# Will this change to a Trainium2 kernel pass its check?

The kernel runs 3 model parts in a row (pythia410, gru, glmedge) on the 8 cores of one Trainium2 chip. It is written with Tile and Bass and kept as a source tree under src/, which a build step joins into one file. The check builds it, runs it in the instruction-level simulator with the race detector on, and compares the outputs with a reference. The source before the change passes.

## The change

~~~diff
--- /dev/null
+++ b/src/common/exchange.py
@@ -0,0 +1,16 @@
+class Channel:
+    def __init__(self, tc, lanes, name, depth=2):
+        self.pool, self.depth, self.k = lanes.pool, depth, 0
+        self.arrive = [tc.alloc_semaphore(f"{name}_arrive{i}") for i in range(depth)]
+        self.sent = [tc.alloc_semaphore(f"{name}_sent{i}") for i in range(depth)]
+    def gather(self, dst, src, pattern, *after):
+        return self._send(dst, src, dict(repeat=pattern), after)
+    def swap(self, dst, src, pattern, *after):
+        return self._send(dst, src, dict(rearrange=pattern), after)
+    def _send(self, dst, src, how, after):
+        g, (turn, i) = self.pool.eng, divmod(self.k, self.depth)
+        self.k += 1
+        self.pool.wait(*after)
+        ins = g.remote_dma_broadcast_einops(dst, src, remote_sem=self.arrive[i], local_sem=self.sent[i], **how)
+        return (self.arrive[i], 16 * (turn + 1)), (self.sent[i], g.remote_dma_broadcast_local_sem_inc * (turn + 1))
+
--- /dev/null
+++ b/src/common/lanes.py
@@ -0,0 +1,18 @@
+class Lane:
+    def __init__(self, tc, eng, name):
+        self.eng, self.sem, self.n, self.seen = eng, tc.alloc_semaphore(f"lane_{name}"), 0, {}
+    def mark(self, ins):
+        ins.then_inc(self.sem, 1)
+        self.n += 1
+        return self.sem, self.n
+    def wait(self, *marks):
+        for sem, n in filter(None, marks):
+            if self.seen.get(sem.num, 0) < n:
+                self.eng.wait_ge(sem, n)
+                self.seen[sem.num] = n
+class Lanes:
+    def __init__(self, tc):
+        nc = tc.nc
+        self.pe, self.act, self.dve = Lane(tc, nc.tensor, "pe"), Lane(tc, nc.scalar, "act"), Lane(tc, nc.vector, "dve")
+        self.pool, self.sp = Lane(tc, nc.gpsimd, "pool"), Lane(tc, nc.sync, "sp")
+
--- a/src/gru/layer.py
+++ b/src/gru/layer.py
@@ -1,4 +1,8 @@
+from types import SimpleNamespace
 from src.common.base import ACT, ALL, ALU, BF16, F32, P, PSUM, bass, gather, identity, rsqrt
+from src.common.exchange import Channel
+from src.common.lanes import Lanes
+from src.gru import steps
 N, KT = 512, 8
 def spec():
     n = "gru_"
@@ -38,12 +42,6 @@
         nc.sync.dma_start(out=x[:], in_=odd.rearrange("k p t -> p k t"))
         xm = cp.tile([P, N], BF16, name="xm")
         nc.sync.dma_start(out=xm[:], in_=odd[bass.ds(pid, 1)].rearrange("k p t -> (k p) t"))
-        drive = cp.tile([P, 3, N], F32, name="drive")
-        for g in range(3):
-            ps = mp.tile([P, 512], F32, name="ps", tag="mm")
-            for k in range(KT):
-                nc.tensor.matmul(ps[:], win[:, k, g, :], x[:, k, :], start=(k == 0), stop=(k == KT - 1))
-            nc.vector.tensor_scalar(drive[:, g, :], ps[:], col[:, 20 + g:21 + g], None, op0=ALU.add)
         h0 = cp.tile([64, 9, P], BF16, name="h0")
         nc.sync.dma_start(out=h0[:, 0:8, :], in_=i["h0"].rearrange("b (k p) -> b k p", p=P))
         nc.sync.dma_start(out=h0[:, 8, :], in_=i["h0"][:, bass.ds(pid * P, P)])
@@ -54,31 +52,22 @@
         nc.vector.tensor_copy(hT[:, 0], tps[:, 0:8])
         state = cp.tile([P, 64], F32, name="state")
         nc.vector.tensor_copy(state[:], tps[:, 8, :])
-        mine = cp.tile([P, 8, 64], BF16, name="mine")
-        for s in range(8):
-            ps = mp.tile([P, 3, 64], F32, name="rec", tag="mm")
-            for g in range(3):
-                for k in range(KT):
-                    nc.tensor.matmul(ps[:, g, :], wbk[:, k, g, :], hT[:, s, k, :], start=(k == 0), stop=(k == KT - 1))
-            ss = slice(s * 64, (s + 1) * 64)
-            a = wp.tile([P, 2, 64], F32, name="a")
-            nc.vector.tensor_tensor(a[:], ps[:, 0:2, :], drive[:, 0:2, ss], op=ALU.add)
-            th = wp.tile([P, 2, 64], F32, name="th")
-            nc.scalar.activation(th[:], a[:], ACT.Tanh, scale=0.5)
-            rb = wp.tile([P, 64], F32, name="rb")
-            nc.vector.scalar_tensor_tensor(rb[:], th[:, 0, :], 1.0, ps[:, 2, :], op0=ALU.add, op1=ALU.mult)
-            nn = wp.tile([P, 64], F32, name="nn")
-            nc.vector.scalar_tensor_tensor(nn[:], rb[:], 0.5, drive[:, 2, ss], op0=ALU.mult, op1=ALU.add)
-            nt = wp.tile([P, 64], F32, name="nt")
-            nc.scalar.activation(nt[:], nn[:], ACT.Tanh)
-            df = wp.tile([P, 64], F32, name="df")
-            nc.vector.tensor_tensor(df[:], state[:], nt[:], op=ALU.subtract)
-            zd = wp.tile([P, 64], F32, name="zd")
-            nc.vector.scalar_tensor_tensor(zd[:], th[:, 1, :], 1.0, df[:], op0=ALU.add, op1=ALU.mult)
-            nc.vector.scalar_tensor_tensor(state[:], zd[:], 0.5, nt[:], op0=ALU.mult, op1=ALU.add)
-            nc.vector.tensor_copy(mine[:, s, :], state[:])
-            every = gather(tc, f"g1s{s}", mine[:, s, :], (P, 64))
-            nc.sync.dma_start(out=hT[:, s + 1], in_=every.rearrange("k p t -> p k t"))
+        m = SimpleNamespace(x=x, win=win, wbk=wbk, ones=ones, hT=hT, state=state)
+        m.brow = cp.tile([1, 3, P], BF16, name="brow")
+        for g in range(3):
+            nc.sync.dma_start(out=m.brow[:, g, :], in_=i["b_in"].rearrange("(o c) -> o c", o=1)[:, bass.ds(pid * P + g * 1024, P)])
+        for k, w in (("th", 2), ("rb", 1), ("nt", 1), ("z", 1), ("u", 1), ("v", 1), ("w", 1)):
+            setattr(m, k, cp.tile([P, w * 64], F32, name=f"m_{k}"))
+        m.mine = cp.tile([P, 2, 64], BF16, name="m_mine")
+        m.banks = [tp.tile([P, 512], F32, name=f"bank{k}", tag="tps") for k in range(2)]
+        m.bank_free, m.sent, m.x_in, m.state_in, m.th_free = [None, None], [None, None], None, None, None
+        with tc.tile_critical(name="gru_steps"):
+            L = Lanes(tc)
+            X = Channel(tc, L, "state")
+            for s in range(8):
+                steps.step(L, X, m, s)
+            L.pe.wait(m.state_in)
+            L.pool.wait(*m.sent)
         ps = mp.tile([P, 512], F32, name="po", tag="mm")
         for k in range(KT):
             nc.tensor.matmul(ps[:].rearrange("p (s t) -> p s t", t=64), wo[:, k, :], hT[:, 1:9, k, :], start=(k == 0), stop=(k == KT - 1))
--- /dev/null
+++ b/src/gru/steps.py
@@ -0,0 +1,37 @@
+from src.common.base import ACT, ALU
+KT, B = 8, 64
+def step(L, X, m, s):
+    pe, act, dve = L.pe, L.act, L.dve
+    bank = m.banks[s % 2]
+    r, z, nd, nb = (bank[:, a * B:(a + 1) * B] for a in range(4))
+    nc, ss = pe.eng, slice(s * B, (s + 1) * B)
+    pe.wait(m.x_in, m.bank_free[s % 2])
+    for g, out in enumerate((r, z, nd)):
+        nc.matmul(out, m.brow[0:1, g, :], m.ones[0:1, 0:B], start=(g == 0), stop=False)
+        for k in range(KT):
+            nc.matmul(out, m.win[:, k, g, :], m.x[:, k, ss], start=False, stop=False)
+    pe.wait(m.state_in)
+    for g, out in ((0, r), (1, z), (2, nb)):
+        for k in range(KT):
+            ins = nc.matmul(out, m.wbk[:, k, g, :], m.hT[:, s, k, :], start=False, stop=(g == 2 and k == KT - 1))
+    done = pe.mark(ins)
+    act.wait(done, m.th_free)
+    t = act.mark(act.eng.activation(m.th[:], bank[:, 0:2 * B], ACT.Tanh, scale=0.5))
+    dve.wait(t, done)
+    a = dve.mark(dve.eng.scalar_tensor_tensor(m.rb[:], m.th[:, 0:B], 1.0, nb, op0=ALU.add, op1=ALU.mult))
+    dve.wait(a)
+    a = dve.mark(dve.eng.scalar_tensor_tensor(m.rb[:], m.rb[:], 0.5, nd, op0=ALU.mult, op1=ALU.add))
+    m.bank_free[s % 2] = a
+    act.wait(a)
+    n = act.mark(act.eng.activation(m.nt[:], m.rb[:], ACT.Tanh))
+    zz = dve.mark(dve.eng.tensor_scalar(m.z[:], m.th[:, B:2 * B], 0.5, 0.5, op0=ALU.mult, op1=ALU.add))
+    dve.wait(zz)
+    m.th_free = dve.mark(dve.eng.tensor_scalar(m.u[:], m.z[:], -1.0, 1.0, op0=ALU.mult, op1=ALU.add))
+    v = dve.mark(dve.eng.tensor_tensor(m.v[:], m.z[:], m.state[:], op=ALU.mult))
+    dve.wait(n, m.th_free)
+    w = dve.mark(dve.eng.tensor_tensor(m.w[:], m.nt[:], m.u[:], op=ALU.mult))
+    dve.wait(w, v, m.sent[s % 2])
+    out = dve.mark(dve.eng.tensor_tensor(m.mine[:, s % 2, :], m.w[:], m.v[:], op=ALU.add))
+    dve.mark(dve.eng.tensor_tensor(m.state[:], m.w[:], m.v[:], op=ALU.add))
+    m.state_in, m.sent[s % 2] = X.gather(m.hT[:, s + 1], m.mine[:, s % 2, :], "R p t -> S p R t", out)
+
~~~

## Review

The change replaces the scheduled recurrence of src/gru/layer.py by a critical section with hand-made semaphores. How are x, win, wbk, ones, hT, state and the PSUM pools set up around it?

~~~text
$ cat -n src/gru/layer.py | sed -n '1,80p'
1	from src.common.base import ACT, ALL, ALU, BF16, F32, P, PSUM, bass, gather, identity, rsqrt
2	N, KT = 512, 8
3	def spec():
4	    n = "gru_"
5	    cols = {n + k: (None, ALL) for k in ("w_o", "w_mup", "w_mdown")}
6	    vecs = {n + k: (ALL,) for k in ("b_o", "b_mup", "b_mdown")}
7	    return cols | vecs
8	def run(tc, ins, odd, out):
9	    nc = tc.nc
10	    i = {k.removeprefix("gru_"): v for k, v in ins.items() if k.startswith("gru_")}
11	    pid = nc.sync.partition_id()
12	    with tc.tile_pool(name="g1c", bufs=1) as cp, tc.tile_pool(name="g1w", bufs=2) as wp, \
13	            tc.tile_pool(name="g1m", bufs=4, space=PSUM) as mp, tc.tile_pool(name="g1t", bufs=2, space=PSUM) as tp:
14	        ident = cp.tile([P, P], BF16, name="ident")
15	        identity(nc, ident)
16	        ones = cp.tile([P, P], BF16, name="ones")
17	        nc.gpsimd.memset(ones[:], 1.0)
18	        vr = cp.tile([23, P], BF16, name="vr")
19	        for r, k, n in ((0, "g_m", 8), (8, "b_m", 8), (16, "b_mup", 2), (18, "b_o", 1), (19, "b_mdown", 1)):
20	            nc.sync.dma_start(out=vr[r:r + n, :], in_=i[k].rearrange("(k p) -> k p", p=P))
21	        for g in range(3):
22	            nc.sync.dma_start(out=vr[20 + g:21 + g, :], in_=i["b_in"].rearrange("(o c) -> o c", o=1)[:, bass.ds(pid * P + g * 1024, P)])
23	        tps = tp.tile([P, 1024], BF16, name="tps")
24	        nc.tensor.transpose(tps[:, 0:23], vr[:, :], ident[0:23, 0:23])
25	        col = cp.tile([P, 23], F32, name="col")
26	        nc.vector.tensor_copy(col[:], tps[:, 0:23])
27	        win = cp.tile([P, KT, 3, P], BF16, name="win")
28	        wbk = cp.tile([P, KT, 3, P], BF16, name="wbk")
29	        for w, k in ((win, "w_in"), (wbk, "w_back")):
30	            for g in range(3):
31	                nc.sync.dma_start(out=w[:, :, g, :], in_=i[k].rearrange("(k p) c -> p k c", p=P)[:, :, bass.ds(pid * P + g * 1024, P)])
32	        wo = cp.tile([P, KT, P], BF16, name="wo")
33	        wup = cp.tile([P, KT, 2 * P], BF16, name="wup")
34	        wdn = cp.tile([P, 16, P], BF16, name="wdn")
35	        for w, k in ((wo, "w_o"), (wup, "w_mup"), (wdn, "w_mdown")):
36	            nc.scalar.dma_start(out=w[:], in_=i[k].rearrange("(k p) c -> p k c", p=P))
37	        x = cp.tile([P, KT, N], BF16, name="x")
38	        nc.sync.dma_start(out=x[:], in_=odd.rearrange("k p t -> p k t"))
39	        xm = cp.tile([P, N], BF16, name="xm")
40	        nc.sync.dma_start(out=xm[:], in_=odd[bass.ds(pid, 1)].rearrange("k p t -> (k p) t"))
41	        drive = cp.tile([P, 3, N], F32, name="drive")
42	        for g in range(3):
43	            ps = mp.tile([P, 512], F32, name="ps", tag="mm")
44	            for k in range(KT):
45	                nc.tensor.matmul(ps[:], win[:, k, g, :], x[:, k, :], start=(k == 0), stop=(k == KT - 1))
46	            nc.vector.tensor_scalar(drive[:, g, :], ps[:], col[:, 20 + g:21 + g], None, op0=ALU.add)
47	        h0 = cp.tile([64, 9, P], BF16, name="h0")
48	        nc.sync.dma_start(out=h0[:, 0:8, :], in_=i["h0"].rearrange("b (k p) -> b k p", p=P))
49	        nc.sync.dma_start(out=h0[:, 8, :], in_=i["h0"][:, bass.ds(pid * P, P)])
50	        hT = cp.tile([P, 9, KT, 64], BF16, name="hT")
51	        tps = tp.tile([P, 9, 64], BF16, name="tps")
52	        for k in range(9):
53	            nc.tensor.transpose(tps[:, k, :], h0[:, k, :], ident[0:64, 0:64])
54	        nc.vector.tensor_copy(hT[:, 0], tps[:, 0:8])
55	        state = cp.tile([P, 64], F32, name="state")
56	        nc.vector.tensor_copy(state[:], tps[:, 8, :])
57	        mine = cp.tile([P, 8, 64], BF16, name="mine")
58	        for s in range(8):
59	            ps = mp.tile([P, 3, 64], F32, name="rec", tag="mm")
60	            for g in range(3):
61	                for k in range(KT):
62	                    nc.tensor.matmul(ps[:, g, :], wbk[:, k, g, :], hT[:, s, k, :], start=(k == 0), stop=(k == KT - 1))
63	            ss = slice(s * 64, (s + 1) * 64)
64	            a = wp.tile([P, 2, 64], F32, name="a")
65	            nc.vector.tensor_tensor(a[:], ps[:, 0:2, :], drive[:, 0:2, ss], op=ALU.add)
66	            th = wp.tile([P, 2, 64], F32, name="th")
67	            nc.scalar.activation(th[:], a[:], ACT.Tanh, scale=0.5)
68	            rb = wp.tile([P, 64], F32, name="rb")
69	            nc.vector.scalar_tensor_tensor(rb[:], th[:, 0, :], 1.0, ps[:, 2, :], op0=ALU.add, op1=ALU.mult)
70	            nn = wp.tile([P, 64], F32, name="nn")
71	            nc.vector.scalar_tensor_tensor(nn[:], rb[:], 0.5, drive[:, 2, ss], op0=ALU.mult, op1=ALU.add)
72	            nt = wp.tile([P, 64], F32, name="nt")
73	            nc.scalar.activation(nt[:], nn[:], ACT.Tanh)
74	            df = wp.tile([P, 64], F32, name="df")
75	            nc.vector.tensor_tensor(df[:], state[:], nt[:], op=ALU.subtract)
76	            zd = wp.tile([P, 64], F32, name="zd")
77	            nc.vector.scalar_tensor_tensor(zd[:], th[:, 1, :], 1.0, df[:], op0=ALU.add, op1=ALU.mult)
78	            nc.vector.scalar_tensor_tensor(state[:], zd[:], 0.5, nt[:], op0=ALU.mult, op1=ALU.add)
79	            nc.vector.tensor_copy(mine[:, s, :], state[:])
80	            every = gather(tc, f"g1s{s}", mine[:, s, :], (P, 64))
~~~

The lines showed single-buffer cp tiles, four mp banks and two tp buffers, with two tps tiles made before the loop; text past line 80 was not shown. Hazards named: remote writes into hT before a slow core has freed those bytes, semaphores cleared late, accumulation flags in a shared bank, waits at the critical edges, and the einops pattern. Where else are remote broadcasts, critical sections and semaphores used in src?

~~~text
$ grep -rnE 'remote_dma|tile_critical|alloc_semaphore|sem_clear|barrier|gru|def gather|then_inc|wait_ge|einops' src
src/main.py:2:from src.gru import layer as gru
src/main.py:5:    return pythia.spec() | gru.spec() | glm.spec()
src/main.py:6:def tile_stack_pythia410_gru_glmedge_kernel(tc, ins, outs):
src/main.py:8:    yT, rows = gru.run(tc, ins, odd, outs[1])
src/NAME:1:stack_pythia410_gru_glmedge
src/gru/layer.py:4:    n = "gru_"
src/gru/layer.py:10:    i = {k.removeprefix("gru_"): v for k, v in ins.items() if k.startswith("gru_")}
src/common/base.py:23:def gather(tc, name, src, shape):
~~~

Where do the library and its stubs define the broadcast and its local increment, since the pair gather and increment of 16 has to fit that code?

~~~text
$ grep -rnE 'remote_dma_broadcast|def tile_critical|def alloc_semaphore' lib/concourse
(library or docs, not printed)
~~~

In src before the change no remote broadcast or critical section appears; src/common/base.py line 23 defines gather. The library search pointed to bass.py lines 811 to 867, tile.py lines 647 to 1151, and tile_rust.pyi lines 734 and 849. What do the docs say on remote broadcast, critical sections and peers?

~~~text
$ grep -rnE 'remote_dma|tile_critical|fresh|cross-core|peer|pending.zero|zero region|has_written|start=' docs
(library or docs, not printed)
~~~

The search of lib pointed to lib/concourse/tile.py lines 647 to 677 for a remote broadcast and its local increment. What does the text around them demand of a transfer?

~~~text
$ cat -n lib/concourse/tile.py | sed -n '615,694p'
(library or docs, not printed)
~~~

The search of lib pointed to lib/concourse/tile_rust.pyi lines 734 and 849 for semaphore allocation and the critical section. Which accesses are ordered at the edges of the section, and on which engines?

~~~text
$ cat -n lib/concourse/tile_rust.pyi | sed -n '849,925p'
(library or docs, not printed)
~~~

Before a remote DMA into a peer the collectives page wants a handshake whose replica group holds that peer; tile.py says that in tc.collective each transfer verb attaches the wait on the entry barrier once per basic block; for tile_critical the stub gives a signature only. The search of docs pointed to 02-tile.md lines 118 to 128. What do the lines from 86 on say about section edges and waits?

~~~text
$ cat -n docs/trainium-docs/programming-models/02-tile.md | sed -n '86,165p'
(library or docs, not printed)
~~~

The library search pointed to lib/concourse/bass.py line 811 for remote_dma_broadcast_einops. What do lines 800 to 879 say about the increments and the pattern?

~~~text
$ cat -n lib/concourse/bass.py | sed -n '800,879p'
(library or docs, not printed)
~~~

The page 02-tile.md says that by default, without done=, the engines used in a section first wait for prior work scheduled by Tile in the same context, of four kinds or more, one being the users of pool tiles; it warns that waits can be met too soon where sync_engine= is an engine other than SP that the body does not use. bass.py gave no counts. The docs lines on PSUM flags show that on TRN2 one start clears the bank's flags in the 32-partition quadrants written. How large is a broadcast's arrival count, and does a raw send take a kernel barrier?

~~~text
$ grep -rnE 'per sender|each sender|16 in all|increments? .*(remote_sem|`remote)|remote_sem.*(increment|by|rises|total)|bir_kernel_barrier|local_sem_inc|repeat=|"R |-> S' lib/concourse/bass_rust.pyi
grep: lib/concourse/bass_rust.pyi: No such file or directory
~~~

For the hazard of remote writes into memory that a slower core still uses, the work ahead of gru.run matters. What does src/main.py run ahead of gru.run?

~~~text
$ cat -n src/main.py | sed -n '1,40p'
1	from src.glmedge import layer as glm
2	from src.gru import layer as gru
3	from src.pythia410 import layer as pythia
4	def input_shard_spec():
5	    return pythia.spec() | gru.spec() | glm.spec()
6	def tile_stack_pythia410_gru_glmedge_kernel(tc, ins, outs):
7	    odd = pythia.run(tc, ins, outs[0])
8	    yT, rows = gru.run(tc, ins, odd, outs[1])
9	    glm.run(tc, ins, yT, rows, outs[2])
~~~

The named stub does not exist, so the count stays open, and src/main.py runs pythia.run directly ahead of gru.run. Which pools, gathers and output transfers does the pythia source hold, and in which order?

~~~text
$ grep -rnE 'tile_pool|gather|dma_start\(out=(out|o)|return|collective|def run|hbm|dram' src/pythia410/layer.py
1:from src.common.base import ACT, ALL, ALU, AX, BF16, CORES, F32, FAR, P, PSUM, bass, gather, identity, rsqrt, scatter_sum
8:    return cols | rows | vecs
9:def run(tc, ins, out):
13:    with tc.tile_pool(name="p1c", bufs=1) as cp, tc.tile_pool(name="p1w", bufs=2) as wp, \
14:            tc.tile_pool(name="p1m", bufs=3, space=PSUM) as mp, tc.tile_pool(name="p1t", bufs=2, space=PSUM) as tp:
182:        every = gather(tc, "p1ag", rows[:].rearrange("p t c -> p (t c)"), (P, T))
184:            nc.sync.dma_start(out=out.rearrange("(t p) c -> p t c", p=P)[:, :, c * P:(c + 1) * P], in_=every[c].rearrange("p (t c) -> p t c", c=P))
187:        return gather(tc, "p1odd", odd[:], (P, 512))
~~~

Still open are the arrival count of a broadcast with repeat, the pattern and the barrier of a raw send. Which lines of the library state the remote_sem increment, the repeat pattern and bir_kernel_barrier?

~~~text
$ grep -rnE 'remote_sem`.*(inc|16|rise|by )|(inc|16|rise).*`remote_sem|repeat="|bir_kernel_barrier`|bir_kernel_barrier:|def remote_dma_broadcast_local_sem_inc|16 // |16 (per|in all|from)|strict_dest`' lib/concourse
(library or docs, not printed)
~~~

The greps showed p1ag at line 182 and p1odd at line 187 of src/pythia410/layer.py, and a library example of repeat "R e -> S R e"; they give bir_kernel_barrier the default None, but state neither the arrival count nor what that default does. The arrival total of 16 and the first send's handshake stay open. Does the changed kernel pass the check?

## Verdict

1. The change replaces Tile's waits and eight gathers by a tile_critical body with lane semaphores and direct broadcasts into hT.
2. Entry and exit: the section passes neither done= nor sync_engine=. For that case 02-tile.md lines 120-121 give, by default, a wait of the section's engines ahead of the body, covering four or more kinds of prior work that Tile scheduled in the context, and hold conflicting accesses after the section until those engines are through; a DMA started inside is left to the kernel; PE waits for the last arrival, Pool for both sends.
3. PSUM: both banks take the two tps buffers. The docs say that on TRN2 start clears the bank's flags in the 32-partition quadrants written, here all of them, so z, nd and nb overwrite first and then add. bank_free follows the last bank read.
4. DVE and ACT: each later wait names a higher count on the same lane, which covers reuse of rb, th, nt, z, u, v, w and state. mine waits for sent.
5. arrive[i]: a peer's send of step s+2 needs this core's send of step s+1, which follows its PE wait for step s. No early count can meet that wait. hT slots are distinct per step.
6. The formula equals the old one: nt + z(state - nt).
7. Open: whether all arrivals of one broadcast round total 16; the value was not read. If it were larger, PE would read hT early.
8. Open: the first send into a slower peer. Gather p1odd, on which x depends, likely orders the peer's earlier users; base.py's gather was not read. The pattern resembles the library's example. Both open risks are weighed as likely harmless.

Forecast: passes.

## The check

~~~text
tile_stack_pythia410_gru_glmedge.py: 8 modules, 582 lines
Relative error of output 0 in the simulator: 3.741e-03
Relative error of output 1 in the simulator: 5.032e-03
Relative error of output 2 in the simulator: 6.118e-03
1 passed
~~~

## What the pass rests on

The check passed with relative errors of 3.741e-03, 5.032e-03 and 6.118e-03, so the two risks left open did not fire in this run; a pass does not show their cause. The order between a peer's broadcast and the matmuls is the wait on m.state_in in src/gru/steps.py. How does the kernel end without that wait?

In src/gru/steps.py pe.wait(m.state_in) holds the recurrent matmuls of each step s after the first until the arrive semaphore reaches the count that the kernel takes for the arrival of hT[:, s]. Without it PE at step 1 has no lane wait left ahead of these matmuls, since x_in and bank_free[1] are None there. It should read hT[:, 1] while ACT and DVE still work on step 0 and before the Pool send of step 0 is issued, so the slot still holds no data of hT.

~~~diff
--- a/src/gru/steps.py
+++ b/src/gru/steps.py
@@ -10,7 +10,6 @@
         nc.matmul(out, m.brow[0:1, g, :], m.ones[0:1, 0:B], start=(g == 0), stop=False)
         for k in range(KT):
             nc.matmul(out, m.win[:, k, g, :], m.x[:, k, ss], start=False, stop=False)
-    pe.wait(m.state_in)
     for g, out in ((0, r), (1, z), (2, nb)):
         for k in range(KT):
             ins = nc.matmul(out, m.wbk[:, k, g, :], m.hT[:, s, k, :], start=False, stop=(g == 2 and k == KT - 1))
~~~

The build should succeed. The run should stop with a bad read: a matmul on PE likely reads bytes of hT reported as uninitialized or potentially conflicting with another tensor, ahead of any race detector report.

~~~text
tile_stack_pythia410_gru_glmedge.py: 8 modules, 581 lines
E   concourse.bass_interp.WorkerFailure: Worker process crashed during simulation: 1 (exit code 1), 2 (exit code 1), 3 (exit code 1), 4 (exit code 1), 5 (exit code 1), 6 (exit code 1), 7 (exit code 1), 8 (exit code 1)
E   Worker 1 raised RuntimeError: Attempt to read data for sbuf tensor hT_2083 (id: 266) accessed memory that's potentially conflicting with
E     - xT_225 (debug: Some(OpDebugInfo(OpDebugInfoData { op_name: None, tensorizer_id: None, filename: Some("tile_stack_pythia410_gru_glmedge.py"), lineno: Some(449), bass_funcname: Some("pythia410_layer__run"), kernel_name: Some("test_tile_stack_pythia410_gru_glmedge:timed_kernel"), 
E    [len(self.mem_ids) = 334]
E   caused by RuntimeError: in instruction I-2212: OpDebugInfo(OpDebugInfoData { op_name: None, tensorizer_id: None, filename: Some("tile_stack_pythia410_gru_glmedge.py"), lineno: Some(236), bass_funcname: Some("gru_steps__step"), kernel_name: Some("test_tile_stack_pythia410_gru_glmedge:timed_kernel"), 
E   (The other workers' errors are in this exception's `raised`, and on stderr.)
1 failed
~~~

## Why

In src/gru/steps.py, at each step after the first, pe.wait(m.state_in) has PE wait on the arrive semaphore of the previous step's broadcast before its matmuls read hT[:, s]. With this wait the changed kernel passed. With that line alone removed, the build succeeded and worker 1 stopped in an instruction of gru_steps, on a read of hT potentially conflicting with xT; this is the check on the bytes read, not the race detector. The message gives no step number. The runs do not isolate the arrival count of 16, the waits on m.sent, the depth of the channel or the order of the first send against slower peers. In these runs the kernel held where the recurrent matmuls were ordered after the arrival of the state they read, and failed where that wait was removed.

Read before the verdict: src/gru/layer.py:1-80, lib/concourse/tile.py:615-694, lib/concourse/tile_rust.pyi:849-925, docs/trainium-docs/programming-models/02-tile.md:86-165, lib/concourse/bass.py:800-879, src/main.py:1-40.
